# Will this change to a Trainium2 kernel pass its check?

The kernel runs 3 model parts in a row (ast, sdxl, stablelm) on the 8 cores of one Trainium2 chip. It is written with Tile and Bass and kept as a source tree under src/, which a build step joins into one file. The check builds it, runs it in the instruction-level simulator with the race detector on, and compares the outputs with a reference. The source before the change passes.

## The change

~~~diff
--- a/src/ast/attention.py
+++ b/src/ast/attention.py
@@ -29,7 +29,7 @@
     k.loaded(f"b_o{i}", nc.vector)
     m = k.dve.tick(nc.vector.tensor_tensor(p.xb[:, :WIDTH], p.x[:, :WIDTH], p.wide_of("b_o", i), op=ALU.add))
     tally, mark = p.got["mix"]
-    k.stream.window(20, (tally, mark))
+    k.stream.window(10, (tally, mark))
     tally.wait(nc.tensor, mark)
     return project(k, p, f"ast{i}_o", p.mix_in, CHUNKS, PIECES, k.arena.banks[0:2], m)
 
--- a/src/ast/layer.py
+++ b/src/ast/layer.py
@@ -4,7 +4,7 @@
 from src.common.attend import attend
 from src.common.consts import clear_qk, zero_row
 from src.common.dims import CORES, OWN
-def run(k, p, fillers, constants, sdxl):
+def run(k, p, fillers, constants, sdxl, after_share):
     nc = k.nc
     clear_qk(k, p.Q, p.K, p.V)
     loaded = k.loaded("x", nc.vector)
@@ -15,11 +15,11 @@
         x = p.x_in if i == 0 else p.x
         qkv(k, p, i, x, pieces, fillers.pop(0))
         p.ones = zero_row(k, p.Q)
-        attend(k, p, HEADS, window=60, filler=constants if i == 0 else None)
+        attend(k, p, HEADS, window=40, filler=constants if i == 0 else None)
         if i == 1:
             sdxl.load_wide(k, ("b_o",))
         pieces = out(k, p, i)
-        pieces = mlp(k, p, i, pieces, i == LAYERS - 1, fillers.pop(0))
+        pieces = mlp(k, p, i, pieces, i == LAYERS - 1, fillers.pop(0), *after_share if i == 1 else ())
     return pieces
 def gather(k, p, y0_all):
     k.dve.wait(k.nc.gpsimd, p.x_mark)
--- a/src/ast/mlp.py
+++ b/src/ast/mlp.py
@@ -1,7 +1,7 @@
 from src.ast.config import CHUNKS, EPS, OWN_BLOCKS, PIECES
 from src.common.dims import ALU, OWN
 from src.common.mlp import Mlp, Norm, biased, hidden, share
-def mlp(k, p, i, pieces, last, filler):
+def mlp(k, p, i, pieces, last, filler, after_share=lambda: None):
     cols = p.cols
     norm = Norm(CHUNKS, EPS, lambda c: cols.get(("g_m", i), c), lambda c: cols.get(("b_m", i), c), on_act=2, groups=(((0, 1), "pair"),))
     c = Mlp(
@@ -13,9 +13,10 @@
         wide=(f"b_down{i}", p.wide_of("b_down", i)),
         norm=norm,
         entry=lambda name, m: (f"ast{i}_up{m // CHUNKS}", m % CHUNKS, m % CHUNKS == CHUNKS - 1),
-        window=45,
+        window=40,
     )
     share(k, p, norm, p.x, pieces, filler)
+    after_share()
     xb_mark = biased(k, p, c)
     hidden(k, p, c)
     sibling(k, p, i)
@@ -48,7 +49,7 @@
         k.stream.release(f"ast{i}_down{j}", m)
     tally, mark = p.got["sum"]
     tally.wait(nc.tensor, mark)
-    k.stream.window(16, (tally, mark))
+    k.stream.window(8, (tally, mark))
     for (_, _, at, cols), bank in zip(PIECES, banks):
         part = slice(at, at + cols)
         ins = nc.tensor.matmul(bank.ap[:OWN, :cols], lhsT=k.ident[:OWN, :OWN], rhs=p.sums_in[:, part], start=False, stop=True)
--- a/src/common/arena.py
+++ b/src/common/arena.py
@@ -49,13 +49,13 @@
     q2=(21760, 3840),
     PTc=(39680, 3840),
     mix_tok=(27904, 2560),
-    hT_all=(6400, 15360),
-    sdxl_part=(21760, 15360),
+    hT_all=(49920, 7680),
+    sdxl_part=(21760, 7680),
     ast_hT=(39680, 2304),
     ast_hid=(41984, 4608),
     ast_part=(46592, 1536),
     ast_sums=(48128, 1536),
-    sums_in=(39680, 17920),
+    sums_in=(39680, 10240),
     hid=(57600, 7680),
     act0=(65280, 768),
     act1=(66048, 768),
--- a/src/common/attend.py
+++ b/src/common/attend.py
@@ -6,6 +6,7 @@
     att = Attention(k, heads, p)
     k.stream.window(window, p.got["v"])
     def after_unit(u):
+        ex.drain("k", "q", "v")
         k.act.wait(nc.gpsimd, k.act.at)
         ex.send("mix", mix_plan(heads, u, p.mixT, p.mix_in))
     ready_qk = [p.got["k"], p.got["q"], (k.pool, p.ones), (k.act, k.act.at)]
--- a/src/main.py
+++ b/src/main.py
@@ -1,16 +1,17 @@
 from src.schedule import run
 ALL = ("core_a", "core_b", "hbm")
+DIE = ("core_b", "hbm")
 def input_shard_spec():
     return {
         "ast_x": (ALL, None),
         "ast_w_up": (None, None, "hbm"),
         "ast_b_up": (None, "hbm"),
         "ast_w_down": (None, "hbm", None),
-        "sdxl_w_down": (ALL, None),
-        "sdxl_w_gate": (None, ALL),
-        "sdxl_w_up": (None, ALL),
-        "sdxl_b_gate": (ALL,),
-        "sdxl_b_up": (ALL,),
+        "sdxl_w_down": (DIE, None),
+        "sdxl_w_gate": (None, DIE),
+        "sdxl_w_up": (None, DIE),
+        "sdxl_b_gate": (DIE,),
+        "sdxl_b_up": (DIE,),
         "sdxl_w_ck": (None, ALL),
         "sdxl_w_cv": (None, ALL),
         "stablelm_w_q": (None, ALL),
--- a/src/schedule.py
+++ b/src/schedule.py
@@ -22,7 +22,7 @@
     a = ast_plan.Plan(k)
     s = sdxl_plan.Plan(k, a)
     q = lm_plan.Plan(k, s)
-    with section(k, "ast", also=(y0_all,)):
+    with section(k, "ast"):
         k.stream.add(stream_order(k, a, s, q))
         k.stream.window(2)
         a.cols.load(nc.sync)
@@ -43,12 +43,10 @@
         def constants():
             s.cols.turn(k.arena.banks[5])
             lm_plan.constants(k, q, *k.arena.banks[4:6])
-        pieces = ast.run(k, a, [warm, warm, lambda: memory.turn(k, s), keys_values], constants, s)
-        ast.gather(k, a, y0_all)
-        memory.send(k, s)
+        pieces = ast.run(k, a, [warm, warm, lambda: memory.turn(k, s), keys_values], constants, s, [lambda: memory.send(k, s)])
         s.load_wide(k, ("b_co", "b_down"))
     with section(k, "sdxl_attention", apart=(y0_all,)):
-        pieces = sdxl.attention(k, s, a.y0, pieces, a.x_mark)
+        pieces = sdxl.attention(k, s, a.y0, pieces, a.x_mark, lambda: ast.gather(k, a, y0_all))
         hand_over(k, y0_all, "y0", ranks=(0,))
     store(tc, outs[0], y0_all)
     with section(k, "sdxl"):
--- a/src/sdxl/config.py
+++ b/src/sdxl/config.py
@@ -1,8 +1,7 @@
 from src.common.heads import Heads
 WIDTH = 1280
 CHUNKS = 10
-OWN_HIDDEN = 640
-OWN_BLOCKS = 5
+OWN_BLOCKS = 10
 MEM = 128
 MEM_CHUNKS = 16
 OWN_KV = 160
--- a/src/sdxl/layer.py
+++ b/src/sdxl/layer.py
@@ -6,11 +6,12 @@
 from src.sdxl.cross_attention import cross
 from src.sdxl.mlp import mlp
 from src.sdxl.self_attention import out, qkv
-def attention(k, p, y0, pieces, x_mark):
+def attention(k, p, y0, pieces, x_mark, gather):
     p.x_mark = x_mark
     qkv(k, p, y0, pieces)
     p.ones = zero_row(k, p.Q)
-    attend(k, p, HEADS, window=90)
+    gather()
+    attend(k, p, HEADS, window=52)
     memory.clear_q2(k, p)
     return out(k, p, y0)
 def rest(k, p, pieces):
--- a/src/sdxl/mlp.py
+++ b/src/sdxl/mlp.py
@@ -1,8 +1,8 @@
-from src.common.dims import ALU, CORES, OWN, P
+from src.common.dims import ALU, OWN, P
 from src.common.heads import token_runs
 from src.common.mlp import Mlp, Norm, biased, hidden, share
 from src.sdxl.config import CHUNKS, EPS, OWN_BLOCKS, PIECES
-ORDER = (3, 4, 5, 0, 1, 2)
+ORDER = (2, 1, 0)
 def mlp(k, p, pieces):
     cols = p.cols
     norm = Norm(
@@ -11,7 +11,7 @@
         lambda c: cols.get("g_m", c),
         lambda c: cols.get("b_m", c),
         on_act=3,
-        groups=(((0, 1), "pair"), ((2, 3), "die"), ((4, 5, 6, 7), "far")),
+        groups=(((0, 1), "pair"), ((2, 3), "die")),
         lands_on=("q", "k", "v", "mix", "memory"),
     )
     c = Mlp(
@@ -22,7 +22,7 @@
         bias=lambda name, m: cols.get(f"b_{name}", m),
         wide=("sdxl_b_down", p.wide_of("b_down")),
         norm=norm,
-        entry=lambda name, m: (f"sdxl_{name}", m, m == OWN_BLOCKS - 1),
+        entry=lambda name, m: (f"sdxl_{name}{m // 5}", m % 5, m % 5 == 4),
         window=60,
     )
     share(k, p, norm, p.x, pieces)
@@ -32,47 +32,49 @@
     return collect(k, p, xb_mark)
 def partial(k, p):
     nc, banks = k.nc, k.arena.banks
-    w = k.stream.use("sdxl_down")
     n = 0
     for tb in ORDER:
         for _, _, at, cols in PIECES:
             bank = banks[n % 6]
             bank.claim(nc.tensor)
             for m in range(OWN_BLOCKS):
+                w = k.stream.use(f"sdxl_down{m // 5}")
                 lhsT = p.hid[:, m, tb * P : (tb + 1) * P]
-                ins = nc.tensor.matmul(bank.ap[:, :cols], lhsT=lhsT, rhs=w[:, m, at : at + cols], start=m == 0, stop=m == OWN_BLOCKS - 1)
+                ins = nc.tensor.matmul(bank.ap[:, :cols], lhsT=lhsT, rhs=w[:, m % 5, at : at + cols], start=m == 0, stop=m == OWN_BLOCKS - 1)
             eng, tally = ((nc.vector, k.dve), (nc.scalar, k.act))[n % 2]
             k.pe.wait(eng, k.pe.tick(ins))
             dst, src = p.part[:, tb, at : at + cols], bank.ap[:, :cols]
             tally.tick(nc.vector.tensor_copy(dst, src) if tally is k.dve else nc.scalar.copy(dst, src))
             bank.give(tally)
             n += 1
-        for slot in range(1, CORES):
-            if (OWN * slot + OWN - 1) // P == tb:
+        for slot in (3, 2, 1):
+            if OWN * slot // P == tb:
                 for tally in (k.dve, k.act):
                     tally.wait(nc.gpsimd, tally.at)
                 send_slot(k, p, slot)
-    k.stream.release("sdxl_down")
+    for i in range(2):
+        k.stream.release(f"sdxl_down{i}")
 def send_slot(k, p, slot):
     runs = token_runs(0, at=OWN * slot)
     moves = [(p.part[q : q + n, chunk, :], p.sums_in[row : row + n, slot, :]) for row, n, chunk, q in runs]
-    k.exchange.send("sums", lambda me, to: moves, distances=(slot,), ends=lambda d: "sums_far" if d > 3 else "sums_near")
+    k.exchange.send("sums", lambda me, to: moves, distances=(slot,), ends=lambda d: f"sums{d}")
 def collect(k, p, xb_mark):
     nc, ex, out = k.nc, k.exchange, []
-    far, near = ex.got("sums_far", 4), ex.got("sums_near", 3)
+    got = {slot: ex.got(f"sums{slot}", 1) for slot in (3, 2, 1)}
     for tally in (k.dve, k.act):
         tally.wait(nc.tensor, tally.at)
     banks = k.arena.banks[0:4]
-    for first, slots, got in ((True, (4, 5, 6, 7), far), (False, (1, 2, 3), near)):
-        got[0].wait(nc.tensor, got[1])
+    for slot in (0, 3, 2, 1):
+        if slot:
+            tally, mark = got[slot]
+            tally.wait(nc.tensor, mark)
         for (_, _, at, cols), bank in zip(PIECES, banks):
             part = slice(at, at + cols)
-            if first:
+            if slot == 0:
                 bank.claim(nc.tensor)
-                nc.tensor.matmul(bank.ap[:OWN, :cols], lhsT=k.ident[:OWN, :OWN], rhs=p.part[:OWN, 0, part], start=True, stop=False)
-            for s in slots:
-                ins = nc.tensor.matmul(bank.ap[:OWN, :cols], lhsT=k.ident[:OWN, :OWN], rhs=p.sums_in[:, s, part], start=False, stop=s == 3)
-            if not first:
+            rhs = p.sums_in[:, slot, part] if slot else p.part[:OWN, 0, part]
+            ins = nc.tensor.matmul(bank.ap[:OWN, :cols], lhsT=k.ident[:OWN, :OWN], rhs=rhs, start=slot == 0, stop=slot == 1)
+            if slot == 1:
                 k.pe.wait(nc.vector, k.pe.tick(ins))
                 k.dve.wait(nc.vector, xb_mark)
                 m = k.dve.tick(nc.vector.tensor_tensor(p.y1[:, part], bank.ap[:OWN, :cols], p.xb[:, part], op=ALU.add))
--- a/src/sdxl/plan.py
+++ b/src/sdxl/plan.py
@@ -1,9 +1,9 @@
 from src.common.arena import KEPT, KEPT_PLAN, SHARED, SHARED_PLAN
 from src.common.consts import Columns
-from src.common.dims import BF16, CORES, F32, HEAD, OWN, P, TOKENS, UNIT
+from src.common.dims import BF16, F32, HEAD, OWN, P, UNIT
 from src.common.stream import Entry, HalfEntry, Side, rows
 from src.common.tally import Slot
-from src.sdxl.config import CHUNKS, HEADS, MEM, MEM_CHUNKS, OWN_BLOCKS, OWN_HIDDEN, OWN_KV, WIDTH
+from src.sdxl.config import CHUNKS, HEADS, MEM, MEM_CHUNKS, OWN_BLOCKS, OWN_KV, WIDTH
 COLUMN_KEYS = ("g_a", "b_a", "g_c", "b_c", "g_m", "b_m", "b_gate", "b_up")
 WIDE_KEYS = ("b_o", "b_co", "b_down")
 def halves(k, key):
@@ -15,9 +15,10 @@
     out = [HalfEntry(f"sdxl_{key}", k.ins[f"sdxl_w_{key}"], CHUNKS, HEADS) for key in ("k", "q", "v")]
     for key in ("o", "cq", "co"):
         out += halves(k, key)
-    for key in ("gate", "up"):
-        out.append(Entry(f"sdxl_{key}", rows(k.ins[f"sdxl_w_{key}"], 0, CHUNKS), CHUNKS, OWN_HIDDEN))
-    out.append(Entry("sdxl_down", rows(k.ins["sdxl_w_down"], 0, OWN_BLOCKS), OWN_BLOCKS, WIDTH))
+    for i in range(2):
+        for key in ("gate", "up"):
+            out.append(Entry(f"sdxl_{key}{i}", rows(k.ins[f"sdxl_w_{key}"], 0, CHUNKS, 640 * i, 640), CHUNKS, 640))
+    out += [Entry(f"sdxl_down{i}", rows(k.ins["sdxl_w_down"], 5 * i, 5), 5, WIDTH) for i in range(2)]
     return out
 class Plan:
     def __init__(self, k, ast):
@@ -47,11 +48,11 @@
         self.PTc = a.shared("PTc", [P, 2 * CHUNKS, OWN], BF16)
         self.mix_tok = a.shared("mix_tok", [OWN, 2 * CHUNKS, HEAD], BF16)
         self.rec = a.kept("stats", [OWN, 2 * CHUNKS], F32, tag="sdxl_rec")
-        self.hT_all = a.shared("hT_all", [P, CORES, CHUNKS, OWN], BF16)
+        self.hT_all = a.shared("hT_all", [P, 4, CHUNKS, OWN], BF16)
         self.acts = [Slot(a.shared(f"act{i}", [P, UNIT], BF16)[:]) for i in range(2)]
-        self.hid = a.shared("hid", [P, OWN_BLOCKS, TOKENS], BF16)
-        self.part = a.shared("sdxl_part", [P, 6, WIDTH], BF16)
-        self.sums_in = a.put("sums_in", [OWN, CORES, WIDTH], BF16, SHARED + SHARED_PLAN["sums_in"][0] - 2 * WIDTH)
+        self.hid = a.shared("hid", [P, OWN_BLOCKS, 4 * OWN], BF16)
+        self.part = a.shared("sdxl_part", [P, 3, WIDTH], BF16)
+        self.sums_in = a.shared("sums_in", [OWN, 4, WIDTH], BF16)
     def wide_of(self, key):
         return self.wide[:, WIDE_KEYS.index(key), :]
     def columns(self, k):
--- a/src/stablelm/heads.py
+++ b/src/stablelm/heads.py
@@ -17,37 +17,42 @@
     k.warm(24, banks[7])
     for tally, mark in p.got["lm_h"]:
         tally.wait(nc.tensor, mark)
-    n = 0
-    for name, out in (("k", p.K), ("q", p.Q)):
-        for b in range(2):
-            bank, spun, turned = banks[n % 2], banks[2 + n % 2], p.turned[n % 2]
-            raw = p.raw[name][:, b, :POSITIONS]
-            k.pe.wait(nc.scalar, project(k, p, name, bank, b))
-            m = k.act.tick(nc.scalar.activation(raw, bank.ap[:, :POSITIONS], ACTF.Identity, bias=p.cols.get(f"b_{name}", b)))
-            bank.give(k.act)
-            k.act.wait(nc.tensor, m)
-            k.act.wait(nc.gpsimd, m)
-            spun.claim(nc.tensor)
-            ins = nc.tensor.matmul(spun.ap[:, :POSITIONS], lhsT=p.tables[:, :P], rhs=raw, start=True, stop=True)
-            k.pe.wait(nc.vector, k.pe.tick(ins))
-            if n >= 2:
-                k.dve.wait(nc.gpsimd, p.sums[n - 2])
-            t = turned[:, :POSITIONS]
-            m = k.pool.tick(nc.gpsimd.tensor_tensor(t, raw, p.cos[:, :POSITIONS], op=ALU.mult))
-            s = p.spun[n % 2][:, :POSITIONS]
-            k.dve.wait(nc.vector, k.dve.tick(nc.vector.tensor_tensor(s, spun.ap[:, :POSITIONS], p.sin[:, :POSITIONS], op=ALU.mult)))
-            spun.give(k.dve)
-            k.pool.wait(nc.vector, m)
-            for side in range(2):
-                rows = slice(side * HEAD, (side + 1) * HEAD)
-                k.dve.tick(nc.vector.tensor_tensor(out[:HEAD, 2 * b + side, :POSITIONS], t[rows], s[rows], op=ALU.add))
-            p.sums.append(k.dve.at)
-            n += 1
-def values(k, p):
+    lag = None
+    for n, (name, b) in enumerate((name, b) for name in ("k", "q") for b in range(2)):
+        bank, raw = banks[n % 2], p.raw[name][:, b, :POSITIONS]
+        k.pe.wait(nc.scalar, project(k, p, name, bank, b))
+        m = k.act.tick(nc.scalar.activation(raw, bank.ap[:, :POSITIONS], ACTF.Identity, bias=p.cols.get(f"b_{name}", b)))
+        bank.give(k.act)
+        if lag:
+            rotate(k, p, *lag)
+        lag = (n, name, b, raw, m)
+    return lag
+def rotate(k, p, n, name, b, raw, ready):
+    nc, spun, turned = k.nc, k.arena.banks[2 + n % 2], p.turned[n % 2]
+    k.act.wait(nc.tensor, ready)
+    k.act.wait(nc.gpsimd, ready)
+    spun.claim(nc.tensor)
+    ins = nc.tensor.matmul(spun.ap[:, :POSITIONS], lhsT=p.tables[:, :P], rhs=raw, start=True, stop=True)
+    k.pe.wait(nc.vector, k.pe.tick(ins))
+    if n >= 2:
+        k.dve.wait(nc.gpsimd, p.sums[n - 2])
+    t = turned[:, :POSITIONS]
+    m = k.pool.tick(nc.gpsimd.tensor_tensor(t, raw, p.cos[:, :POSITIONS], op=ALU.mult))
+    s = p.spun[n % 2][:, :POSITIONS]
+    k.dve.wait(nc.vector, k.dve.tick(nc.vector.tensor_tensor(s, spun.ap[:, :POSITIONS], p.sin[:, :POSITIONS], op=ALU.mult)))
+    spun.give(k.dve)
+    k.pool.wait(nc.vector, m)
+    for side in range(2):
+        rows, out = slice(side * HEAD, (side + 1) * HEAD), (p.K if name == "k" else p.Q)
+        k.dve.tick(nc.vector.tensor_tensor(out[:HEAD, 2 * b + side, :POSITIONS], t[rows], s[rows], op=ALU.add))
+    p.sums.append(k.dve.at)
+def values(k, p, lag):
     nc, banks = k.nc, k.arena.banks
     for b in range(2):
         bank = banks[4 + b]
         k.pe.wait(nc.scalar, project(k, p, "v", bank, b))
+        if b == 0:
+            rotate(k, p, *lag)
         k.act.tick(nc.scalar.activation(p.vT[:, b, :POSITIONS], bank.ap[:, :POSITIONS], ACTF.Identity, bias=p.cols.get("b_v", b)))
         bank.give(k.act)
     k.act.wait(nc.tensor, k.act.at)
--- a/src/stablelm/layer.py
+++ b/src/stablelm/layer.py
@@ -18,8 +18,7 @@
     for eng in (nc.scalar, nc.vector):
         k.pool.wait(eng, k.pool.at)
     residual(k, p)
-    qk(k, p)
-    values(k, p)
+    values(k, p, qk(k, p))
 def rest(k, p):
     k.act.wait(k.nc.tensor, k.act.at)
     attention(k, p)
--- a/src/stablelm/plan.py
+++ b/src/stablelm/plan.py
@@ -49,7 +49,7 @@
         self.anglesT = a.put("lm_anglesT", [32, 2, POSITIONS], BF16, scratch + 192)
     def columns(self, k):
         parts = [(key, k.ins[f"stablelm_{key}"][:]) for key in COLUMN_KEYS]
-        return Columns(k, "lm", KEPT + KEPT_PLAN["cols"][0] + 768, parts, SHARED + SHARED_PLAN["scratch"][0] + 512)
+        return Columns(k, "lm", KEPT + KEPT_PLAN["cols"][0] + 832, parts, SHARED + SHARED_PLAN["scratch"][0] + 512)
     def load_angles(self, k):
         queue = k.nc.sync
         for i, key in enumerate(("cos", "sin")):
~~~

## Review

The diff changes three entries in the plan table of src/common/arena.py: hT_all goes to 49920 and shrinks to 7680, sums_in shrinks to 10240, sdxl_part shrinks to 7680. Which tiles lie in the shared and kept regions at those offsets, and how large is each?

~~~text
$ cat -n src/common/arena.py | sed -n '1,80p'
1	from src.common.dims import BANK, BF16, F32, P
2	from src.common.tally import Slot
3	RING = 91 * 1024
4	KEPT = RING
5	KEPT_PLAN = dict(
6	    ident=(0, 256),
7	    cols=(256, 1024),
8	    wide=(1280, 9216),
9	    x=(10496, 5120),
10	    xb=(15616, 5120),
11	    xn=(20736, 2560),
12	    hT=(23296, 1920),
13	    mix_in=(25216, 1920),
14	    stats=(27136, 192),
15	    small=(27328, 64),
16	    nm2=(27392, 64),
17	    nmb=(27456, 64),
18	    recs=(27520, 64),
19	    onehot=(27584, 1024),
20	    nmc=(28608, 64),
21	    nmcT=(28672, 1152),
22	    kvc=(29824, 832),
23	    lm_tables=(30656, 512),
24	    lm_cos=(31168, 672),
25	    lm_sin=(31840, 672),
26	    lm_masks=(32512, 512),
27	    idle=(33024, 1024),
28	)
29	KEPT_BYTES = 34048
30	SHARED = KEPT + KEPT_BYTES
31	SHARED_PLAN = dict(
32	    qT=(0, 1920),
33	    kT=(1920, 1920),
34	    v=(3840, 2560),
35	    Q=(6400, 3840),
36	    K=(10240, 4608),
37	    V=(14848, 3840),
38	    PT0=(18688, 4608),
39	    PT1=(23296, 4608),
40	    mixT=(27904, 2304),
41	    mixn0=(30208, 384),
42	    mixn1=(30592, 384),
43	    scratch=(30976, 2304),
44	    KTc=(33280, 2560),
45	    Vc=(35840, 3840),
46	    sdxl_hT=(57600, 3840),
47	    mem=(62208, 4096),
48	    memT=(51968, 4096),
49	    q2=(21760, 3840),
50	    PTc=(39680, 3840),
51	    mix_tok=(27904, 2560),
52	    hT_all=(6400, 15360),
53	    sdxl_part=(21760, 15360),
54	    ast_hT=(39680, 2304),
55	    ast_hid=(41984, 4608),
56	    ast_part=(46592, 1536),
57	    ast_sums=(48128, 1536),
58	    sums_in=(39680, 17920),
59	    hid=(57600, 7680),
60	    act0=(65280, 768),
61	    act1=(66048, 768),
62	    lm_hT=(0, 12288),
63	    lm_xres=(12288, 1536),
64	    lm_mix_all=(13824, 10240),
65	    lm_q=(24064, 1344),
66	    lm_k=(25408, 1344),
67	    lm_t0=(26752, 1344),
68	    lm_t1=(28096, 1344),
69	    lm_spun0=(29440, 1344),
70	    lm_spun1=(30784, 1344),
71	    lm_Q=(32128, 2688),
72	    lm_K=(34816, 2688),
73	    lm_PT0=(37504, 1920),
74	    lm_PT1=(39424, 1920),
75	    lm_V=(41344, 1600),
76	    lm_mix=(42944, 1536),
77	    lm_mixT=(44480, 1280),
78	    lm_vT=(45760, 1344),
79	    lm_x_odd=(47104, 2560),
80	    lm_y=(49664, 1536),
~~~

The table puts the new hT_all at 49920 to 57600, over memT (51968 to 56064) and below hid at 57600; sums_in now ends at 49920; cols is 1024 bytes. Hazards so far: hT_all over memT, and the column tables after the lm offset moved from 768 to 832. From the diff in src/sdxl/plan.py: what are the sizes and places of the sdxl tiles and columns?

~~~text
$ cat -n src/sdxl/plan.py | sed -n '1,80p'
1	from src.common.arena import KEPT, KEPT_PLAN, SHARED, SHARED_PLAN
2	from src.common.consts import Columns
3	from src.common.dims import BF16, CORES, F32, HEAD, OWN, P, TOKENS, UNIT
4	from src.common.stream import Entry, HalfEntry, Side, rows
5	from src.common.tally import Slot
6	from src.sdxl.config import CHUNKS, HEADS, MEM, MEM_CHUNKS, OWN_BLOCKS, OWN_HIDDEN, OWN_KV, WIDTH
7	COLUMN_KEYS = ("g_a", "b_a", "g_c", "b_c", "g_m", "b_m", "b_gate", "b_up")
8	WIDE_KEYS = ("b_o", "b_co", "b_down")
9	def halves(k, key):
10	    w = k.ins[f"sdxl_w_{key}"]
11	    return [Entry(f"sdxl_{key}{i}", rows(w, 0, CHUNKS, 640 * i, 640), CHUNKS, 640) for i in range(2)]
12	def memory_weights(k):
13	    return [Entry(f"sdxl_{key}", rows(k.ins[f"sdxl_w_{key}"], 0, MEM_CHUNKS), MEM_CHUNKS, OWN_KV) for key in ("ck", "cv")]
14	def weights(k):
15	    out = [HalfEntry(f"sdxl_{key}", k.ins[f"sdxl_w_{key}"], CHUNKS, HEADS) for key in ("k", "q", "v")]
16	    for key in ("o", "cq", "co"):
17	        out += halves(k, key)
18	    for key in ("gate", "up"):
19	        out.append(Entry(f"sdxl_{key}", rows(k.ins[f"sdxl_w_{key}"], 0, CHUNKS), CHUNKS, OWN_HIDDEN))
20	    out.append(Entry("sdxl_down", rows(k.ins["sdxl_w_down"], 0, OWN_BLOCKS), OWN_BLOCKS, WIDTH))
21	    return out
22	class Plan:
23	    def __init__(self, k, ast):
24	        a = k.arena
25	        self.got = ast.got
26	        self.cols = self.columns(k)
27	        self.x = a.kept("x", [OWN, WIDTH], F32, tag="sdxl_x")
28	        self.xb = a.kept("xb", [OWN, WIDTH], F32, tag="sdxl_xb")
29	        self.y1 = a.kept("x", [OWN, WIDTH], BF16, tag="sdxl_y1")
30	        self.wide = a.kept("wide", [OWN, len(WIDE_KEYS), WIDTH], BF16, tag="sdxl_wide")
31	        self.h_pair, self.h_pair_read = a.shared("sdxl_hT", [P, 2, CHUNKS, OWN], BF16), None
32	        self.qT, self.kT = (a.shared(n, [P, CHUNKS // 2, 2 * OWN], BF16, tag=f"sdxl_{n}") for n in ("qT", "kT"))
33	        self.v = a.shared("v", [OWN, 2, WIDTH // 2], BF16, tag="sdxl_v")
34	        self.Q, self.K, self.V, self.PT, self.mixn, self.mix_in = ast.Q, ast.K, ast.V, ast.PT, ast.mixn, ast.mix_in
35	        self.maxima = ast.maxima
36	        self.mixT = a.shared("mixT", [P, 3 * UNIT], BF16, tag="sdxl_mixT")
37	        self.mem = a.shared("mem", [MEM, MEM_CHUNKS * P], BF16)
38	        self.memT = a.shared("memT", [P, MEM_CHUNKS, MEM], BF16)
39	        self.k_own = a.kept("kvc", [P, 2, MEM], BF16, tag="k_own")
40	        self.v_own = a.put("v_own", [MEM, OWN_KV], BF16, KEPT + KEPT_PLAN["kvc"][0] + 512)
41	        self.KTc = a.shared("KTc", [P, CHUNKS, MEM], BF16)
42	        self.Vc = a.shared("Vc", [MEM, 2 * CHUNKS, HEAD + 2], BF16)
43	        self.onehot = a.kept("onehot", [P, 4, P], BF16)
44	        self.q2 = a.shared("q2", [P, CHUNKS, 2, OWN], BF16)
45	        self.nmc = a.kept("nmc", [OWN, 2 * CHUNKS], BF16)
46	        self.nmcT = a.kept("nmcT", [P, 3, 2 * OWN], BF16)
47	        self.PTc = a.shared("PTc", [P, 2 * CHUNKS, OWN], BF16)
48	        self.mix_tok = a.shared("mix_tok", [OWN, 2 * CHUNKS, HEAD], BF16)
49	        self.rec = a.kept("stats", [OWN, 2 * CHUNKS], F32, tag="sdxl_rec")
50	        self.hT_all = a.shared("hT_all", [P, CORES, CHUNKS, OWN], BF16)
51	        self.acts = [Slot(a.shared(f"act{i}", [P, UNIT], BF16)[:]) for i in range(2)]
52	        self.hid = a.shared("hid", [P, OWN_BLOCKS, TOKENS], BF16)
53	        self.part = a.shared("sdxl_part", [P, 6, WIDTH], BF16)
54	        self.sums_in = a.put("sums_in", [OWN, CORES, WIDTH], BF16, SHARED + SHARED_PLAN["sums_in"][0] - 2 * WIDTH)
55	    def wide_of(self, key):
56	        return self.wide[:, WIDE_KEYS.index(key), :]
57	    def columns(self, k):
58	        parts = [(key, k.ins[f"sdxl_{key}"][:]) for key in COLUMN_KEYS]
59	        return Columns(k, "sdxl", KEPT + KEPT_PLAN["cols"][0] + 480, parts, SHARED + SHARED_PLAN["scratch"][0] + 256)
60	    def early_items(self, k):
61	        return [
62	            Side("mem", lambda: k.side("mem", self.mem[:], k.ins["sdxl_mem"][:, :]), 4096),
63	            *memory_weights(k),
64	        ]
65	    def load_wide(self, k, keys):
66	        k.dve.wait(k.nc.sync, k.dve.at)
67	        for key in keys:
68	            k.side(f"sdxl_{key}", self.wide_of(key), k.ins[f"sdxl_{key}"][:].partition_broadcast(OWN))
~~~

src/sdxl/plan.py line 7 names eight column keys, line 59 puts the table 480 bytes into cols and its staging 256 bytes into scratch. The diff doubles the gate and up shards, so these rows grow. The call to Columns on line 59 points to the class in src/common/consts.py: how many bytes do table and staging take, and what limits the rows?

~~~text
$ cat -n src/common/consts.py | sed -n '1,75p'
1	from src.common.dims import ACTF, ALU, BF16, F32, P
2	def identity(k):
3	    nc, ident = k.nc, k.ident
4	    m = k.pool.tick(nc.gpsimd.memset(ident[:], 1.0))
5	    k.pool.wait(nc.gpsimd, m)
6	    k.pool.tick(
7	        nc.gpsimd.affine_select(
8	            out=ident[:], in_=ident[:], pattern=[[1, P]], compare_op=ALU.is_equal, fill=0.0, base=0, channel_multiplier=-1
9	        )
10	    )
11	    k.ident_mark = k.pool.at
12	class Columns:
13	    def __init__(self, k, name, offset, parts, rows_at):
14	        self.k, self.name, self.parts, self.first = k, f"{name}_cols", parts, {}
15	        total, self.layer_cols = 0, {}
16	        for key, src in parts:
17	            n = src[0].shape[0] if isinstance(src, list) else src.shape[-1] // P
18	            self.first[key] = total
19	            self.layer_cols[key] = n // 2
20	            total += n
21	        assert total <= P
22	        self.total = total
23	        self.rows = k.arena.put(f"{name}_rows", [P, P], BF16, rows_at)
24	        self.cols = k.arena.put(f"{name}_cols", [P, total], F32, offset)
25	    def load(self, queue, keys=None):
26	        for key, src in self.parts:
27	            at = self.first[key]
28	            if keys is not None and key not in keys:
29	                continue
30	            if isinstance(src, list):
31	                self.k.side_by_half(self.name, [self.rows[at : at + src[0].shape[0], :]], [[s] for s in src], queue)
32	            else:
33	                n = src.shape[-1] // P
34	                self.k.side(self.name, self.rows[at : at + n, :], src.rearrange("(n p) -> n p", p=P), queue)
35	    def turn(self, bank):
36	        k, nc = self.k, self.k.nc
37	        k.loaded(self.name, nc.tensor)
38	        k.pool.wait(nc.tensor, k.ident_mark)
39	        bank.claim(nc.tensor)
40	        out = bank.ap.bitcast(BF16)[:, : self.total]
41	        m = k.pe.tick(nc.tensor.transpose(out, self.rows[: self.total, :], k.ident[: self.total, : self.total]))
42	        k.pe.wait(nc.vector, m)
43	        m = k.dve.tick(nc.vector.tensor_copy(self.cols[:], out))
44	        bank.give(k.dve)
45	        for eng in (nc.vector, nc.scalar):
46	            k.dve.wait(eng, m)
47	    def get(self, key, start=0, n=1):
48	        key, layer = key if key not in self.first else (key, 0)
49	        at = self.first[key] + layer * self.layer_cols[key] + start
50	        return self.cols[:, at : at + n]
51	def clear_qk(k, Q, K, V):
52	    nc = k.nc
53	    k.dve.tick(nc.vector.memset(Q[64:P], 0.0))
54	    k.dve.tick(nc.vector.memset(K[64:P], 0.0))
55	    k.dve.tick(nc.vector.memset(V[:, :, 64::66], 1.0))
56	    k.dve.wait(nc.scalar, k.dve.at)
57	    k.act.tick(nc.scalar.activation(K[64:65], K[64:65], ACTF.Copy, scale=0.0, bias=1.0))
58	def zero_row(k, Q):
59	    nc = k.nc
60	    k.pe.wait(nc.gpsimd, k.pe.at)
61	    k.pool.wait(nc.gpsimd, k.pool.at)
62	    return k.pool.tick(nc.gpsimd.memset(Q[64:65], 0.0))
~~~

The diff moves the lm table of src/stablelm/plan.py from 768 to 832 inside cols, which the arena table ends at 1024. Which keys and tiles does that plan hold, and do they fit behind the sdxl columns and beside the staging in scratch?

~~~text
$ cat -n src/stablelm/plan.py | sed -n '1,75p'
1	import numpy as np
2	from src.common.arena import KEPT, KEPT_PLAN, SHARED, SHARED_PLAN
3	from src.common.consts import Columns
4	from src.common.dims import ALU, BF16, CORES, F32, HEAD, P
5	from src.common.stream import Entry, rows
6	from src.common.tally import Slot, Tally
7	from src.stablelm.config import CHUNKS, HEADS, NEVER, OWN, OWN_COLS, PADDED, POSITIONS, ROTARY, WIDTH, Y_WIDTH
8	COLUMN_KEYS = ("g_a", "b_a", "b_q", "b_k", "b_v")
9	def weights(k):
10	    return [Entry(f"lm_{key}", rows(k.ins[f"stablelm_w_{key}"], 0, CHUNKS), CHUNKS, OWN_COLS) for key in ("k", "q", "v", "o")]
11	def tables():
12	    t = np.zeros((P, 2 * P), np.float32)
13	    for m in range(P):
14	        e = m % HEAD
15	        if e < ROTARY:
16	            t[m + ROTARY, m] = -1.0
17	        elif e < 2 * ROTARY:
18	            t[m - ROTARY, m] = 1.0
19	        t[e % ROTARY if e < 2 * ROTARY else ROTARY, P + m] = 1.0
20	    return t
21	class Plan:
22	    def __init__(self, k, sdxl):
23	        a = k.arena
24	        self.got, self.y1 = sdxl.got, sdxl.y1
25	        self.cols = self.columns(k)
26	        self.tables = a.kept("lm_tables", [P, 2 * P], BF16)
27	        self.cos, self.sin = a.kept("lm_cos", [P, PADDED], BF16), a.kept("lm_sin", [P, PADDED], BF16)
28	        self.masks = a.kept("lm_masks", [P, 2, P], BF16)
29	        self.hT = a.kept("hT", [P, CHUNKS, OWN], BF16, tag="lm_hT_own")
30	        self.hT_all = a.shared("lm_hT", [P, CORES, CHUNKS, OWN], BF16)
31	        self.mix_all = a.shared("lm_mix_all", [P, CORES, 2, POSITIONS], BF16)
32	        self.xres = a.shared("lm_xres", [P, 3, OWN_COLS], BF16)
33	        self.raw = {n: a.shared(f"lm_{n}", [P, 2, PADDED], BF16) for n in ("q", "k")}
34	        self.turned = [a.shared(f"lm_t{i}", [P, PADDED], F32) for i in range(2)]
35	        self.spun = [a.shared(f"lm_spun{i}", [P, PADDED], F32) for i in range(2)]
36	        self.Q, self.K = (a.shared(n, [P, HEADS, PADDED], BF16) for n in ("lm_Q", "lm_K"))
37	        self.vT = a.shared("lm_vT", [P, 2, PADDED], BF16)
38	        self.V = a.shared("lm_V", [P, 3, HEADS, HEAD + 2], BF16)
39	        self.mix = a.shared("lm_mix", [P, 3, HEADS, HEAD], BF16)
40	        self.PT = [Slot(a.shared(f"lm_PT{i}", [P, 3, POSITIONS], BF16)[:]) for i in range(2)]
41	        self.mixT = a.shared("lm_mixT", [P, 2, POSITIONS], BF16)
42	        self.x_odd = a.shared("lm_x_odd", [OWN, Y_WIDTH], BF16)
43	        self.y = a.shared("lm_y", [P, 3, OWN_COLS], BF16)
44	        self.nmb, self.recs = a.kept("nmb", [P, 4, 4], BF16, tag="lm_nmb"), sdxl.maxima[2]
45	        at = SHARED + SHARED_PLAN["lm_rows"][0]
46	        self.rows = [a.put(f"lm_rows{t}", [P, WIDTH], BF16, at + 2 * WIDTH * t) for t in range(3)]
47	        scratch = SHARED + SHARED_PLAN["scratch"][0] + 768
48	        self.angles = a.put("lm_angles", [P, 2, 3, ROTARY], BF16, scratch)
49	        self.anglesT = a.put("lm_anglesT", [32, 2, POSITIONS], BF16, scratch + 192)
50	    def columns(self, k):
51	        parts = [(key, k.ins[f"stablelm_{key}"][:]) for key in COLUMN_KEYS]
52	        return Columns(k, "lm", KEPT + KEPT_PLAN["cols"][0] + 768, parts, SHARED + SHARED_PLAN["scratch"][0] + 512)
53	    def load_angles(self, k):
54	        queue = k.nc.sync
55	        for i, key in enumerate(("cos", "sin")):
56	            src = k.ins[f"stablelm_{key}"]
57	            k.side("lm_angles", self.angles[:, i, 0:2, :], src[0 : 2 * P, :].rearrange("(c p) f -> p c f", p=P), queue)
58	            k.side("lm_angles", self.angles[: POSITIONS - 2 * P, i, 2, :], src[2 * P :, :], queue)
59	    def load_table(self, k):
60	        table = k.nc.inline_tensor(tables(), name="lm_table")
61	        k.loads["lm_table"] = Tally(k.tc, "load_lm_table")
62	        k.loads["lm_table"].tick(k.nc.gpsimd.dma_start(out=self.tables[:], in_=table[:]), 16)
63	def constants(k, p, bank_a, bank_b):
64	    nc, pool = k.nc, nc_pool(k)
65	    p.cols.turn(bank_a)
66	    k.loaded("lm_angles", nc.tensor)
67	    k.loaded("lm_table", nc.tensor)
68	    for i in range(2):
69	        bank = bank_b
70	        bank.claim(nc.tensor)
71	        out = bank.ap.bitcast(BF16)
72	        for c in range(3):
73	            n = min(P, POSITIONS - c * P)
74	            ins = nc.tensor.transpose(out[:ROTARY, c * P : c * P + n], p.angles[:n, i, c, :], k.ident[:n, :n])
75	        k.pe.wait(nc.vector, k.pe.tick(ins))
~~~

Columns.turn stages through the rows tiles, 256 bytes apart (offsets 256 and 512 in scratch), and line 21 caps the rows at 128; widths are still unread. Open: hT_all over memT, the earlier memory.send, the gather moved past the ast section, y0_all dropped from also. From the diff in src/schedule.py: where is y0_all placed, and which sections claim it?

~~~text
$ cat -n src/schedule.py | sed -n '1,80p'
1	from concourse import mybir
2	from src.ast import layer as ast
3	from src.ast import plan as ast_plan
4	from src.common.chip import rank_of
5	from src.common.consts import identity
6	from src.common.core import Core
7	from src.common.dims import BF16, TOKENS
8	from src.common.norm import NormBuffers
9	from src.common.section import hand_over, section
10	from src.sdxl import layer as sdxl
11	from src.sdxl import memory
12	from src.sdxl import plan as sdxl_plan
13	from src.stablelm import layer as lm
14	from src.stablelm import plan as lm_plan
15	from src.stablelm.config import BLOCKS
16	def run(tc, ins, outs):
17	    nc = tc.nc
18	    k = Core(tc, ins, outs)
19	    k.norm = NormBuffers(k)
20	    y0_all = nc.dram_tensor("y0_all", [TOKENS, 768], BF16)
21	    y1_all = nc.dram_tensor("y1_all", [TOKENS, 1280], BF16)
22	    a = ast_plan.Plan(k)
23	    s = sdxl_plan.Plan(k, a)
24	    q = lm_plan.Plan(k, s)
25	    with section(k, "ast", also=(y0_all,)):
26	        k.stream.add(stream_order(k, a, s, q))
27	        k.stream.window(2)
28	        a.cols.load(nc.sync)
29	        k.stream.window(16)
30	        s.cols.load(nc.sync)
31	        q.cols.load(nc.sync)
32	        q.load_angles(k)
33	        q.load_table(k)
34	        k.start_warm()
35	        identity(k)
36	        k.norm.start(k)
37	        memory.constants(k, s)
38	        def keys_values():
39	            memory.keys(k, s)
40	            memory.values(k, s)
41	        def warm():
42	            k.warm(8, k.arena.banks[5])
43	        def constants():
44	            s.cols.turn(k.arena.banks[5])
45	            lm_plan.constants(k, q, *k.arena.banks[4:6])
46	        pieces = ast.run(k, a, [warm, warm, lambda: memory.turn(k, s), keys_values], constants, s)
47	        ast.gather(k, a, y0_all)
48	        memory.send(k, s)
49	        s.load_wide(k, ("b_co", "b_down"))
50	    with section(k, "sdxl_attention", apart=(y0_all,)):
51	        pieces = sdxl.attention(k, s, a.y0, pieces, a.x_mark)
52	        hand_over(k, y0_all, "y0", ranks=(0,))
53	    store(tc, outs[0], y0_all)
54	    with section(k, "sdxl"):
55	        pieces = sdxl.rest(k, s, pieces)
56	    with section(k, "lm_heads", apart=(y1_all,)):
57	        lm.heads(k, q, pieces)
58	        sdxl.gather(k, s, y1_all)
59	        hand_over(k, y1_all, "y1", ranks=(0,))
60	    store(tc, outs[1], y1_all)
61	    with section(k, "lm_attention", apart=q.rows):
62	        lm.rest(k, q)
63	        for t in range(3):
64	            hand_over(k, q.rows[t], f"lm_y{t}", ranks=(0,))
65	        k.exchange.drain()
66	    for (first, n), rows in zip(BLOCKS, q.rows):
67	        store(tc, outs[2][first : first + n, :], rows)
68	    print("loads outside the windows:", k.stream.late)
69	def stream_order(k, a, s, q):
70	    items, early = a.items(k), s.early_items(k)
71	    def before(name, new):
72	        at = [e.name for e in items].index(name)
73	        items[at:at] = new
74	    before("ast1_k", early[:1])
75	    before("ast1_up0", early[1:])
76	    return items + sdxl_plan.weights(k) + lm_plan.weights(k)
77	def store(tc, out, src):
78	    for arm in tc.SwitchCoreId([mybir.EngineType.SP]):
79	        if rank_of(arm) == 0:
80	            tc.nc.sync.dma_start(out=out[:, :], in_=src[: out.shape[0], :])
~~~

The diff adds one ex.drain call, new tallies sums1 to sums3, and moves sends. Where in src/common are drain and lands_on used, and where are section and the windows defined?

~~~text
$ grep -rnE 'def |drain\(|lands_on|\.window\(' src/common
src/common/proj.py:2:def block_T(k, out, w, col, hT, chunks, n=OWN):
src/common/proj.py:6:def tokens_major(k, out, hT, w, chunks, col, cols, first=0, start=True, stop=True):
src/common/norm.py:3:    def __init__(self, k):
src/common/norm.py:11:    def start(self, k):
src/common/norm.py:13:def statistics(k, pieces, eps, again=0):
src/common/norm.py:30:def layer_norm(k, x, pieces, eps, blocks, gain, shift, banks, on_act, targets=None, out=None, cols=None, again=0, filler=None):
src/common/section.py:6:def section(k, name, apart=(), also=()):
src/common/section.py:18:def hand_over(k, tensor, name, ranks=range(CORES)):
src/common/arena.py:86:    def __init__(self, nc):
src/common/arena.py:95:    def put(self, name, shape, dtype, offset):
src/common/arena.py:99:    def kept(self, name, shape, dtype, tag=None):
src/common/arena.py:102:    def shared(self, name, shape, dtype, tag=None):
src/common/arena.py:105:    def _fit(self, name, shape, dtype, offset, size):
src/common/chip.py:10:def rank_of(arm):
src/common/chip.py:12:def place_of(arm, rank):
src/common/core.py:8:    def __init__(self, tc, ins, outs):
src/common/core.py:20:    def start_warm(self):
src/common/core.py:23:    def warm(self, n, bank):
src/common/core.py:31:    def side(self, name, out, in_, queue=None):
src/common/core.py:35:    def side_by_half(self, name, outs, halves, queue=None):
src/common/core.py:43:    def loaded(self, name, *engines):
src/common/stream.py:8:    def __init__(self, name, src, chunks, cols):
src/common/stream.py:15:    def __init__(self, name, w, chunks, heads):
src/common/stream.py:20:    def __init__(self, name, emit, size):
src/common/stream.py:23:    def __init__(self, k):
src/common/stream.py:29:    def add(self, items):
src/common/stream.py:34:    def use(self, name, eng=None):
src/common/stream.py:42:    def release(self, name, mark=None):
src/common/stream.py:44:    def window(self, kilobytes, *after):
src/common/stream.py:53:    def _next(self):
src/common/stream.py:80:    def _half(self, e, part, half):
src/common/stream.py:87:    def _step(self, moves, by_rank=False, loads=1):
src/common/stream.py:101:def rows(w, first, chunks, col=0, cols=None):
src/common/mlp.py:4:    def __init__(self, chunks, eps, gain, shift, on_act, groups, lands_on=(), **layer_norm):
src/common/mlp.py:6:        self.groups, self.lands_on, self.layer_norm = groups, lands_on, layer_norm
src/common/mlp.py:8:    def __init__(self, layer, chunks, blocks, gated, bias, wide, norm, entry, window):
src/common/mlp.py:12:def share(k, p, c, x, pieces, filler=None, buffer=None, blocks=None):
src/common/mlp.py:24:    if c.lands_on:
src/common/mlp.py:25:        ex.drain(*c.lands_on)
src/common/mlp.py:32:def biased(k, p, c):
(97 lines in all)
~~~

src/schedule.py puts y0_all in DRAM of 768 columns, claims it in the ast section through also and in sdxl_attention through apart, and hands it over by rank 0; share in src/common/mlp.py line 25 drains the lands_on names. Where are drain, got, send and the memory sends, over the whole of src/?

~~~text
$ grep -rnE 'drain\(|def send|def got|def _?sen|got\[|ex(change)?\.(send|got)\(|class Exchange|def gather|"memory"|\.memT|hT_all' src
src/sdxl/self_attention.py:21:    for tally, mark in [*p.h_ready, p.got["pair_a"]]:
src/sdxl/self_attention.py:31:    tally, mark = p.got["mix"]
src/sdxl/layer.py:18:def gather(k, p, y1_all):
src/sdxl/layer.py:20:    k.exchange.send("y1", lambda me, to: [(p.y1[:, :], y1_all[me * OWN : (me + 1) * OWN, :])] if to == 0 else [])
src/sdxl/layer.py:21:    k.exchange.got("y1", CORES)
src/sdxl/mlp.py:15:        lands_on=("q", "k", "v", "mix", "memory"),
src/sdxl/mlp.py:56:def send_slot(k, p, slot):
src/sdxl/mlp.py:59:    k.exchange.send("sums", lambda me, to: moves, distances=(slot,), ends=lambda d: "sums_far" if d > 3 else "sums_near")
src/sdxl/mlp.py:62:    far, near = ex.got("sums_far", 4), ex.got("sums_near", 3)
src/sdxl/mlp.py:67:        got[0].wait(nc.tensor, got[1])
src/sdxl/plan.py:38:        self.memT = a.shared("memT", [P, MEM_CHUNKS, MEM], BF16)
src/sdxl/plan.py:50:        self.hT_all = a.shared("hT_all", [P, CORES, CHUNKS, OWN], BF16)
src/sdxl/memory.py:29:        dst = p.memT[:, 8 * h : 8 * h + 8, :]
src/sdxl/memory.py:32:    p.memT_mark = k.act.at
src/sdxl/memory.py:36:    k.act.wait(nc.tensor, p.memT_mark)
src/sdxl/memory.py:41:                bank.ap[:rows, col : col + MEM], lhsT=w[:, c, col : col + rows], rhs=p.memT[:, c, :], start=c == 0, stop=c == MEM_CHUNKS - 1
src/sdxl/memory.py:54:        ins = nc.tensor.matmul(bank.ap[:, :OWN_KV], lhsT=p.memT[:, c, :], rhs=w[:, c, :], start=c == 0, stop=c == MEM_CHUNKS - 1)
src/sdxl/memory.py:61:def send(k, p):
src/sdxl/memory.py:63:    k.exchange.send("memory", lambda me, to: key_moves(p, me) + value_moves(p, me))
src/sdxl/memory.py:64:    p.got["memory"] = k.exchange.got("memory", 8)
src/sdxl/cross_attention.py:108:    tally, mark = p.got["memory"]
src/schedule.py:65:        k.exchange.drain()
src/common/arena.py:52:    hT_all=(6400, 15360),
src/common/mlp.py:15:    buffer = p.hT_all if buffer is None else buffer
src/common/mlp.py:25:        ex.drain(*c.lands_on)
src/common/mlp.py:29:    ex.send(c.groups[-1][1], to_slot, distances=list(names), ends=lambda d: names[d])
src/common/mlp.py:31:        p.got[name] = ex.got(name, sum(1 for s in slots if s))
src/common/mlp.py:43:        tally, mark = p.got[got]
src/common/mlp.py:60:                        rhs=p.hT_all[:, slots[0] : slots[-1] + 1, j, :],
src/common/exchange.py:6:class Exchange:
src/common/exchange.py:14:    def sent(self, name):
src/common/exchange.py:18:    def send(self, name, plan, distances=range(CORES), ends=None):
src/common/exchange.py:60:    def got(self, name, senders):
src/common/exchange.py:62:    def drain(self, *names):
src/common/attend.py:7:    k.stream.window(window, p.got["v"])
src/common/attend.py:10:        ex.send("mix", mix_plan(heads, u, p.mixT, p.mix_in))
src/common/attend.py:11:    ready_qk = [p.got["k"], p.got["q"], (k.pool, p.ones), (k.act, k.act.at)]
src/common/attend.py:16:    att.run(ready_qk, [p.got["v"]], after_unit)
src/common/attend.py:17:    p.got["mix"] = ex.got("mix", 8 * heads.slots)
src/common/qkv.py:15:        k.exchange.send(name, plan)
(65 lines in all)
~~~

The grep showed exchange.py holding send, got and drain; memory.send sends to all with got of 8, and cross_attention line 108 consumes it. Open: which semaphore does each send name use, sums1 to sums3 included, and what does drain do for the new drain("k","q","v") in after_unit?

~~~text
$ cat -n src/common/exchange.py | sed -n '1,80p'
1	from concourse import bass
2	from src.common.chip import ARMS, ENGINES, FAR, NEAR, place_of, rank_of
3	from src.common.dims import CORES
4	from src.common.tally import Tally
5	PORTS = 32
6	class Exchange:
7	    def __init__(self, k):
8	        self.k, self.nc = k, k.nc
9	        self.arrivals, self.departures = {}, {}
10	    def arrived(self, name):
11	        if name not in self.arrivals:
12	            self.arrivals[name] = Tally(self.k.tc, f"arrived_{name}")
13	        return self.arrivals[name]
14	    def sent(self, name):
15	        if name not in self.departures:
16	            self.departures[name] = Tally(self.k.tc, f"sent_{name}")
17	        return self.departures[name]
18	    def send(self, name, plan, distances=range(CORES), ends=None):
19	        ends = ends or (lambda d: name)
20	        for d in distances:
21	            self.arrived(ends(d))
22	        counts, idle = set(), []
23	        for arm in self.nc.gpsimd.switch_core_id(n=ARMS):
24	            me = rank_of(arm)
25	            transfers = []
26	            for mask, group in ((NEAR, range(0, 4)), (FAR, range(4, 8))):
27	                pieces = []
28	                for d in group:
29	                    if d not in distances:
30	                        continue
31	                    moves = plan(me, me ^ d)
32	                    end = dict(write_sem=self.arrived(ends(d)).sem, **place_of(arm, me ^ d))
33	                    moves = [m for src, dst in moves for m in cut(src, dst)]
34	                    if mask == FAR:
35	                        moves = moves[len(moves) // 2 :] + moves[: len(moves) // 2]
36	                    pieces += [([src], [bass.Dst(dst, **end)]) for src, dst in moves]
37	                if pieces:
38	                    transfers.append(bass.RemoteDMATransfer(dma_engine_mask=mask, pieces=pieces))
39	            if transfers:
40	                self.nc.gpsimd.remote_dma_fused(transfers, local_sem=self.sent(name).sem)
41	                counts.add(ENGINES * len(transfers))
42	            else:
43	                idle.append(rank_of(arm))
44	        assert len(counts) == 1, (name, counts)
45	        if idle:
46	            for arm in self.nc.gpsimd.switch_core_id(n=ARMS):
47	                if rank_of(arm) in idle:
48	                    self.nc.gpsimd.sem_inc(self.sent(name).sem, max(counts))
49	        self.sent(name).expect(counts.pop())
50	    def spread(self, name, src, slot):
51	        near = lambda d: name if d < 2 else f"{name}{d}"
52	        self.send(name, lambda me, to: [(src, slot(me))], distances=(0, 1, 2, 4, 6), ends=near)
53	        marks = [self.got(name, 2)]
54	        for d in (2, 4, 6):
55	            tally, mark = self.got(f"{name}{d}", 1)
56	            marks.append((tally, mark))
57	            tally.wait(self.nc.gpsimd, mark)
58	            self.send(f"{name}_on", lambda me, to, d=d: [(slot(me ^ d), slot(me ^ d))], distances=(1,))
59	        return marks + [self.got(f"{name}_on", 3)]
60	    def got(self, name, senders):
61	        return self.arrived(name), self.arrived(name).expect(ENGINES * senders)
62	    def drain(self, *names):
63	        for name, tally in self.departures.items():
64	            if not names or name in names:
65	                tally.wait(self.nc.gpsimd, tally.at)
66	def cut(src, dst):
67	    side = dst if "SB" in str(dst.space) else src
68	    first, n = side.start_partition(), side.shape[0]
69	    edges = [0] + [e for e in range(1, n) if (first + e) % PORTS == 0] + [n]
70	    return [(src[a:z], dst[a:z]) for a, z in zip(edges, edges[1:])]
~~~

From the grep, line 60 of src/common/mlp.py reads hT_all by slots and line 25 drains lands_on. Which slot and group order does share use after the cut to four slots, and what guards the peers' bytes?

~~~text
$ cat -n src/common/mlp.py | sed -n '1,80p'
1	from src.common.dims import ACTF, ALU, OWN, P
2	from src.common.norm import layer_norm
3	class Norm:
4	    def __init__(self, chunks, eps, gain, shift, on_act, groups, lands_on=(), **layer_norm):
5	        self.chunks, self.eps, self.gain, self.shift, self.on_act = chunks, eps, gain, shift, on_act
6	        self.groups, self.lands_on, self.layer_norm = groups, lands_on, layer_norm
7	class Mlp:
8	    def __init__(self, layer, chunks, blocks, gated, bias, wide, norm, entry, window):
9	        self.layer, self.chunks, self.blocks, self.gated = layer, chunks, blocks, gated
10	        self.bias, self.wide, self.groups, self.norm, self.entry, self.window = bias, wide, norm.groups, norm, entry, window
11	        self.width = chunks * P
12	def share(k, p, c, x, pieces, filler=None, buffer=None, blocks=None):
13	    nc, ex = k.nc, k.exchange
14	    sources = [(x[:, a:z], tally, mark) for a, z, tally, mark in pieces]
15	    buffer = p.hT_all if buffer is None else buffer
16	    out, sent = buffer[:, 0], ex.sent(c.groups[-1][1])
17	    for eng in (nc.vector, nc.scalar):
18	        sent.wait(eng, sent.at)
19	        if p.h_pair_read:
20	            p.h_pair_read[0].wait(eng, p.h_pair_read[1])
21	    p.h_ready = layer_norm(k, x, sources, c.eps, blocks or c.chunks, c.gain, c.shift, k.arena.banks[6:8], c.on_act, out=out, filler=filler, **c.layer_norm)
22	    for tally, mark in p.h_ready:
23	        tally.wait(nc.gpsimd, mark)
24	    if c.lands_on:
25	        ex.drain(*c.lands_on)
26	    src = out.rearrange("p c n -> p (c n)")
27	    names = {s: name for slots, name in c.groups for s in slots if s}
28	    to_slot = lambda me, to: [(src, buffer[:, me ^ to].rearrange("p c n -> p (c n)"))]
29	    ex.send(c.groups[-1][1], to_slot, distances=list(names), ends=lambda d: names[d])
30	    for slots, name in c.groups:
31	        p.got[name] = ex.got(name, sum(1 for s in slots if s))
32	def biased(k, p, c):
33	    k.loaded(c.wide[0], k.nc.vector)
34	    return k.dve.tick(k.nc.vector.tensor_tensor(p.xb[:, : c.width], p.x[:, : c.width], c.wide[1], op=ALU.add))
35	def hidden(k, p, c):
36	    nc, banks = k.nc, k.arena.banks
37	    unit = 0
38	    k.warm(5, banks[5])
39	    names = ("gate", "up") if c.gated else ("up",)
40	    for tally, mark in p.h_ready:
41	        tally.wait(nc.tensor, mark)
42	    for slots, got in c.groups:
43	        tally, mark = p.got[got]
44	        tally.wait(nc.tensor, mark)
45	        if slots is c.groups[-1][0]:
46	            k.stream.window(c.window, (tally, mark))
47	        n = len(slots)
48	        cols = slice(slots[0] * OWN, (slots[-1] + 1) * OWN)
49	        for m in range(c.blocks):
50	            out = p.hid[:, m, cols]
51	            for i, name in enumerate(names):
52	                bank = banks[(len(names) * unit + i) % 6]
53	                entry, block, last = c.entry(name, m)
54	                w = k.stream.use(entry)
55	                bank.claim(nc.tensor)
56	                for j in range(c.chunks):
57	                    ins = nc.tensor.matmul(
58	                        bank.ap[:, : n * OWN].rearrange("p (r n) -> p r n", r=n),
59	                        lhsT=w[:, j, block * P : (block + 1) * P],
60	                        rhs=p.hT_all[:, slots[0] : slots[-1] + 1, j, :],
61	                        start=j == 0,
62	                        stop=j == c.chunks - 1,
63	                    )
64	                mark = k.pe.tick(ins)
65	                if last and slots is c.groups[-1][0]:
66	                    k.stream.release(entry, mark)
67	                bias, src = c.bias(name, m), bank.ap[:, : n * OWN]
68	                if i == 0:
69	                    act = p.acts[unit % 2] if c.gated else None
70	                    k.pe.wait(nc.scalar, mark)
71	                    if c.gated:
72	                        act.claim(nc.scalar)
73	                    a = k.act.tick(nc.scalar.activation(act.ap[:, : n * OWN] if c.gated else out, src, ACTF.Gelu_apprx_tanh, bias=bias))
74	                    bank.give(k.act)
75	                else:
76	                    k.pe.wait(nc.vector, mark)
77	                    k.act.wait(nc.vector, a)
78	                    k.dve.tick(nc.vector.scalar_tensor_tensor(out, src, bias, act.ap[:, : n * OWN], ALU.add, ALU.mult))
79	                    bank.give(k.dve)
80	                    act.give(k.dve)
~~~

The diff drops y0_all from also in the ast section of src/schedule.py and moves the gather into a section with it apart. What do also and apart claim in src/common/section.py, and what does hand_over need?

~~~text
$ cat -n src/common/section.py | sed -n '1,45p'
1	from contextlib import contextmanager
2	from src.common.dims import CORES
3	from src.common.chip import ARMS, rank_of
4	from src.common.tally import Tally
5	@contextmanager
6	def section(k, name, apart=(), also=()):
7	    fin = Tally(k.tc, f"done_{name}")
8	    done = {(fin.sem, 1): [t[:] for t in [*k.arena.placed, *also] if t not in apart] + [k.arena.psum[:]]}
9	    k.section_done = done
10	    with k.tc.tile_critical(name=name, done=done):
11	        pool = k.nc.gpsimd
12	        for t in [*k.arena.placed, *also, *(t for t in apart if t not in k.arena.placed)]:
13	            pool.clobber_nop([pool.lower_ap(t[:])])
14	        yield
15	        for tally in (k.pe, k.act, k.dve, k.pool):
16	            tally.wait(pool, tally.at)
17	        pool.sem_inc(fin.sem, 1)
18	def hand_over(k, tensor, name, ranks=range(CORES)):
19	    nc, arrived = k.nc, k.exchange.arrived(name)
20	    fin = Tally(k.tc, f"handed_{name}")
21	    for arm in nc.gpsimd.switch_core_id(n=ARMS):
22	        if rank_of(arm) in ranks:
23	            nc.gpsimd.wait_ge(arrived.sem, arrived.at)
24	    nc.gpsimd.sem_inc(fin.sem, 1)
25	    k.section_done[fin.sem, 1] = [tensor[:]]
~~~

exchange.py lines 20 to 49 give one arrival semaphore per end name and a departure semaphore per send name, and lines 62 to 65 have drain waiting on departures on gpsimd; mlp.py lines 43 and 44 wait for each group's arrivals on the tensor engine. clobber_nop covers apart too. Open: who waits for the y0 departure and x_mark now, and who still touches Q, K, V, qT, kT at offsets 0 to 18688 once the other die may run ahead?

~~~text
$ grep -rnE 'self\.y0|x_mark|"y0"|y0[,\[]|[pl]\.(qT|kT|Q|K|V|PT)\b|drain\(|sent\(' src
src/sdxl/self_attention.py:7:def qkv(k, p, y0, pieces):
src/sdxl/self_attention.py:19:    share(k, p, norm, y0, pieces, lambda: k.warm(8, k.arena.banks[5]), buffer=p.h_pair, blocks=WRAP // 128)
src/sdxl/self_attention.py:28:    k.dve.wait(nc.vector, p.x_mark)
src/sdxl/self_attention.py:29:    k.dve.tick(nc.vector.tensor_tensor(p.xb[:, :WRAP], y0[:, :], bias[:, :WRAP], op=ALU.add))
src/sdxl/self_attention.py:30:    m = k.dve.tick(nc.vector.tensor_tensor(p.xb[:, WRAP:], y0[:, : WIDTH - WRAP], bias[:, WRAP:], op=ALU.add))
src/sdxl/self_attention.py:34:    ex.sent("y0").wait(nc.vector, ex.sent("y0").at)
src/sdxl/layer.py:9:def attention(k, p, y0, pieces, x_mark):
src/sdxl/layer.py:10:    p.x_mark = x_mark
src/sdxl/layer.py:11:    qkv(k, p, y0, pieces)
src/sdxl/layer.py:12:    p.ones = zero_row(k, p.Q)
src/sdxl/layer.py:19:    k.dve.wait(k.nc.gpsimd, p.x_mark)
src/sdxl/mlp.py:81:    p.x_mark = k.dve.at
src/sdxl/memory.py:18:    nc, banks, sums = k.nc, k.arena.banks, k.exchange.sent("sums")
src/sdxl/cross_attention.py:110:    k.exchange.sent("mix").wait(nc.vector, k.exchange.sent("mix").at)
src/schedule.py:51:        pieces = sdxl.attention(k, s, a.y0, pieces, a.x_mark)
src/schedule.py:52:        hand_over(k, y0_all, "y0", ranks=(0,))
src/schedule.py:65:        k.exchange.drain()
src/common/mlp.py:16:    out, sent = buffer[:, 0], ex.sent(c.groups[-1][1])
src/common/mlp.py:25:        ex.drain(*c.lands_on)
src/common/exchange.py:14:    def sent(self, name):
src/common/exchange.py:40:                self.nc.gpsimd.remote_dma_fused(transfers, local_sem=self.sent(name).sem)
src/common/exchange.py:48:                    self.nc.gpsimd.sem_inc(self.sent(name).sem, max(counts))
src/common/exchange.py:49:        self.sent(name).expect(counts.pop())
src/common/exchange.py:62:    def drain(self, *names):
src/common/attend.py:12:    ex.sent("mix").wait(nc.scalar, ex.sent("mix").at)
src/common/attend.py:23:        self.Q, self.K, self.V, self.mixT, self.PT, self.mixn = p.Q, p.K, p.V, p.mixT, p.PT, p.mixn
src/common/qkv.py:11:    for name, out in (("k", p.kT), ("q", p.qT)):
src/common/qkv.py:14:        plan = k_plan(s.heads, p.kT, p.K) if name == "k" else q_plan(s.heads, p.qT, p.Q)
src/common/qkv.py:32:                k.exchange.sent("v").wait(eng, k.exchange.sent("v").at)
src/common/qkv.py:46:    k.exchange.send("v", v_plan(s.heads, p.v, p.V))
src/common/qkv.py:63:            k.exchange.sent(name).wait(eng, k.exchange.sent(name).at)
src/common/residual.py:13:    p.x_mark = k.dve.at
src/ast/layer.py:9:    clear_qk(k, p.Q, p.K, p.V)
src/ast/layer.py:12:    p.x_mark = k.dve.tick(nc.vector.tensor_copy(p.x[:, :WIDTH], p.x_in[:]))
src/ast/layer.py:17:        p.ones = zero_row(k, p.Q)
src/ast/layer.py:25:    k.dve.wait(k.nc.gpsimd, p.x_mark)
src/ast/layer.py:26:    k.exchange.send("y0", lambda me, to: [(p.y0[:, :], y0_all[me * OWN : (me + 1) * OWN, :])] if to == 0 else [])
src/ast/layer.py:27:    k.exchange.got("y0", CORES)
src/ast/mlp.py:31:    ex.sent("sum").wait(nc.vector, ex.sent("sum").at)
src/ast/mlp.py:60:    p.x_mark = k.dve.at
(55 lines in all)
~~~

src/common/exchange.py lines 50 to 59 spread data over distances to all eight ranks, while the changed sdxl mlp only ties four. From the grep hit at line 108 of src/sdxl/cross_attention.py: which tiles, waits and readers stand in the cross attention, and does any lie in bytes 0 to 12288?

~~~text
$ cat -n src/sdxl/cross_attention.py | sed -n '50,125p'
50	    k.pe.wait(nc.scalar, k.pe.tick(ins))
51	    k.act.tick(nc.scalar.copy(p.nmcT[:count, g, :], out))
52	    bank.give(k.act)
53	    return k.act.at
54	def probs(k, p, g, mark):
55	    nc = k.nc
56	    first, count = GROUPS[g]
57	    k.act.wait(nc.tensor, mark)
58	    marks = []
59	    for half in range(count // 2):
60	        bank = k.arena.banks[2 + half]
61	        bank.claim(nc.tensor)
62	        for j in range(2):
63	            pair = first + 2 * half + j
64	            out = bank.ap[:, j * 2 * OWN : (j + 1) * 2 * OWN]
65	            nc.tensor.matmul(out, lhsT=p.KTc[:, pair, :], rhs=p.q2[:, pair].rearrange("p s n -> p (s n)"), start=True, stop=False)
66	            ins = nc.tensor.matmul(out, lhsT=p.onehot[:, pair - first, :], rhs=p.nmcT[:, g, :], start=False, stop=True)
67	        k.pe.wait(nc.scalar, k.pe.tick(ins))
68	        dst = p.PTc[:, 2 * first + 4 * half : 2 * first + 4 * half + 4, :].rearrange("p h n -> p (h n)")
69	        marks.append(k.act.tick(nc.scalar.activation(dst, bank.ap[:, : 4 * OWN], ACTF.Exp, scale=SCALE)))
70	        bank.give(k.act)
71	    return marks
72	def values(k, p, g, marks):
73	    nc = k.nc
74	    first, count = GROUPS[g]
75	    for half in range(count // 2):
76	        bank = k.arena.banks[4 + half]
77	        k.act.wait(nc.tensor, marks[half])
78	        bank.claim(nc.tensor)
79	        heads = slice(2 * first + 4 * half, 2 * first + 4 * half + 4)
80	        for j in range(4):
81	            h = heads.start + j
82	            ins = nc.tensor.matmul(bank.ap[:OWN, j * V_COLS : (j + 1) * V_COLS], lhsT=p.PTc[:, h, :], rhs=p.Vc[:, h, :V_COLS], start=True, stop=True)
83	        k.pe.wait(nc.vector, k.pe.tick(ins))
84	        src = bank.ap[:OWN, : 4 * V_COLS].rearrange("t (j e) -> t j e", j=4)
85	        rec = p.rec[:, heads]
86	        k.dve.wait(nc.vector, k.dve.tick(nc.vector.reciprocal(rec, src[:, :, HEAD])))
87	        wide = rec.unsqueeze(2).to_broadcast([OWN, 4, HEAD])
88	        k.dve.tick(nc.vector.tensor_tensor(p.mix_tok[:, heads, :], src[:, :, :HEAD], wide, op=ALU.mult))
89	        bank.give(k.dve)
90	    return k.dve.at
91	def turn(k, p, g, mark):
92	    nc, bank = k.nc, k.arena.banks[6]
93	    first, count = GROUPS[g]
94	    k.dve.wait(nc.tensor, mark)
95	    bank.claim(nc.tensor)
96	    out = bank.ap.bitcast(BF16)
97	    for j in range(count):
98	        src = p.mix_tok[:, 2 * (first + j) : 2 * (first + j) + 2, :].rearrange("t h e -> t (h e)")
99	        ins = nc.tensor.transpose(out[:, j * OWN : (j + 1) * OWN], src, k.ident[:OWN, :OWN])
100	    k.pe.wait(nc.scalar, k.pe.tick(ins))
101	    src = out[:, : count * OWN].rearrange("e (j t) -> e j t", j=count)
102	    k.act.tick(nc.scalar.copy(p.mix_in[:, first : first + count, :], src))
103	    bank.give(k.act)
104	def cross(k, p, pieces):
105	    nc = k.nc
106	    k.pool.wait(nc.tensor, k.pool.at)
107	    queries(k, p, pieces)
108	    tally, mark = p.got["memory"]
109	    tally.wait(nc.tensor, mark)
110	    k.exchange.sent("mix").wait(nc.vector, k.exchange.sent("mix").at)
111	    k.pe.wait(nc.scalar, k.pe.at)
112	    marks = [scores(k, p, n) for n in range(4)]
113	    rows = [maxima(k, p, 0, marks[1])]
114	    marks.append(scores(k, p, 4))
115	    done = [probs(k, p, 0, rows[0])]
116	    rows.append(maxima(k, p, 1, marks[3]))
117	    rows.append(maxima(k, p, 2, marks[4]))
118	    done.append(probs(k, p, 1, rows[1]))
119	    m = values(k, p, 0, done[0])
120	    done.append(probs(k, p, 2, rows[2]))
121	    turn(k, p, 0, m)
122	    m = values(k, p, 1, done[1])
123	    turn(k, p, 1, m)
124	    m = values(k, p, 2, done[2])
125	    k.loaded("sdxl_b_co", nc.vector)
~~~

The grep put the y0 departure wait at self_attention.py line 34, after the got["mix"] use of line 31; its output stopped at 40 of 55 lines, so later lines are unseen. Cross attention lines 50 to 125 read KTc, Vc, q2, PTc and mix_tok, none below byte 12288; queries was not read. Does the changed kernel pass the check?

## Verdict

1. The change cuts the sdxl MLP to four ranks, moves hT_all to 49920-57600, sends memory and gathers y0 at other times, and delays the lm rotation. 2. Bytes: sums_in is 39680 + 4*1280*2 = 49920 and ends where hT_all starts. hT_all overlaps memT (51968-56064); memT readers are the PE lines 41 and 54 of memory.py, and a peer's hT_all write needs the memory arrivals (cross_attention.py 108), whose send follows those reads. 3. KTc and Vc (33280-39680) lie below ast_hT at 39680, so the earlier memory writes miss the ast MLP tiles. 4. sdxl slot s begins at token 96s, in block 0, 1 or 2; ORDER (2, 1, 0) has written each slot's blocks before its send, and each of sums1 to sums3 has one sender and one use. 5. The y0 source is guarded by self_attention.py 34, emitted after the gather; y1_all already uses the apart and gather pattern. 6. The other die may now run ahead and spread into lm_hT (0-12288), but its cross attention follows the mix arrivals of all eight; the cross lines read touch nothing there. Open: queries and the lm readers were not read. 7. Rotation keeps its act, pool, dve and bank waits; banks alternate as before. Columns: the width of lm tables was not read, likely 38 columns, 832 + 152 = 984 below 1024. 8. Weighing most is item 6, judged likely closed.

Forecast: passes.

## The check

~~~text
tile_stack_ast_sdxl_stablelm.py: 37 modules, 2106 lines
Relative error of output 0 in the simulator: 3.789e-03
Relative error of output 1 in the simulator: 4.636e-03
Relative error of output 2 in the simulator: 4.658e-03
1 passed
~~~

## What the pass rests on

The kernel passed, so the verdict holds, though it proves no single cause. The sdxl column table grew to 80 columns of 4 bytes from byte 480 of cols, ending at 800, if the widths are as computed. The diff sets the lm table at 832. What offset line does the changed plan hold?

~~~text
$ cat -n src/stablelm/plan.py | sed -n '48,54p'
48	        self.angles = a.put("lm_angles", [P, 2, 3, ROTARY], BF16, scratch)
49	        self.anglesT = a.put("lm_anglesT", [32, 2, POSITIONS], BF16, scratch + 192)
50	    def columns(self, k):
51	        parts = [(key, k.ins[f"stablelm_{key}"][:]) for key in COLUMN_KEYS]
52	        return Columns(k, "lm", KEPT + KEPT_PLAN["cols"][0] + 832, parts, SHARED + SHARED_PLAN["scratch"][0] + 512)
53	    def load_angles(self, k):
54	        queue = k.nc.sync
~~~

Columns.get in src/common/consts.py hands out single columns of a table. Where in src/ are b_up and b_gate columns fetched, and by which table, so that an overlap at byte 768 of cols would meet a read after the lm table is turned?

~~~text
$ grep -rnE 'cols\.(get|turn)|b_up|OWN_BLOCKS =' src
src/main.py:8:        "ast_b_up": (None, "hbm"),
src/main.py:14:        "sdxl_b_up": (DIE,),
src/sdxl/self_attention.py:12:        lambda c: cols.get("g_a", c),
src/sdxl/self_attention.py:13:        lambda c: cols.get("b_a", c),
src/sdxl/config.py:4:OWN_BLOCKS = 10
src/sdxl/mlp.py:11:        lambda c: cols.get("g_m", c),
src/sdxl/mlp.py:12:        lambda c: cols.get("b_m", c),
src/sdxl/mlp.py:22:        bias=lambda name, m: cols.get(f"b_{name}", m),
src/sdxl/plan.py:7:COLUMN_KEYS = ("g_a", "b_a", "g_c", "b_c", "g_m", "b_m", "b_gate", "b_up")
src/sdxl/cross_attention.py:11:    g, b = (lambda c: cols.get("g_c", c)), (lambda c: cols.get("b_c", c))
src/schedule.py:44:            s.cols.turn(k.arena.banks[5])
src/ast/config.py:5:OWN_BLOCKS = 12
src/ast/layer.py:13:    p.cols.turn(k.arena.banks[0])
src/ast/mlp.py:6:    norm = Norm(CHUNKS, EPS, lambda c: cols.get(("g_m", i), c), lambda c: cols.get(("b_m", i), c), on_act=2, groups=(((0, 1), "pair"),))
src/ast/mlp.py:12:        bias=lambda name, m: cols.get(("b_up", i), m),
src/ast/plan.py:7:COLUMN_KEYS = ("g_a", "b_a", "g_m", "b_m", "b_up")
src/ast/attention.py:8:    norm = Norm(CHUNKS, EPS, lambda c: cols.get(("g_a", i), c), lambda c: cols.get(("b_a", i), c), on_act=2, groups=(((0, 1), "pair_a"),))
src/stablelm/inputs.py:18:        lambda c: cols.get("g_a", c),
src/stablelm/inputs.py:19:        lambda c: cols.get("b_a", c),
src/stablelm/plan.py:65:    p.cols.turn(bank_a)
src/stablelm/heads.py:24:        m = k.act.tick(nc.scalar.activation(raw, bank.ap[:, :POSITIONS], ACTF.Identity, bias=p.cols.get(f"b_{name}", b)))
src/stablelm/heads.py:56:        k.act.tick(nc.scalar.activation(p.vT[:, b, :POSITIONS], bank.ap[:, :POSITIONS], ACTF.Identity, bias=p.cols.get("b_v", b)))
~~~

Line 52 of src/stablelm/plan.py holds 832, and OWN_BLOCKS of sdxl is 10. schedule.py line 44 turns the sdxl columns before the lm table of stablelm/plan.py line 65, and sdxl/mlp.py line 22 reads b_up much later. Does putting the old offset back let the lm table cover the grown sdxl columns and fail the first read there?

The choice of byte 832 keeps the lm column table behind the grown sdxl table. Four-way shards give b_gate and b_up ten columns each, so the sdxl table runs from 480 to 480 + 4*80 = 800. At 768 the lm table starts on sdxl column (768 - 480)/4 = 72, which is b_up block 2, as b_up starts at column 70. The lm turn copies over it after the sdxl turn, so the DVE operation in hidden that adds the b_up bias of block 2 should find bytes last written through lm_cols.

~~~diff
--- a/src/stablelm/plan.py
+++ b/src/stablelm/plan.py
@@ -49,7 +49,7 @@
         self.anglesT = a.put("lm_anglesT", [32, 2, POSITIONS], BF16, scratch + 192)
     def columns(self, k):
         parts = [(key, k.ins[f"stablelm_{key}"][:]) for key in COLUMN_KEYS]
-        return Columns(k, "lm", KEPT + KEPT_PLAN["cols"][0] + 832, parts, SHARED + SHARED_PLAN["scratch"][0] + 512)
+        return Columns(k, "lm", KEPT + KEPT_PLAN["cols"][0] + 768, parts, SHARED + SHARED_PLAN["scratch"][0] + 512)
     def load_angles(self, k):
         queue = k.nc.sync
         for i, key in enumerate(("cos", "sin")):
~~~

Bad read: the simulator should stop in the sdxl section, likely at line 78 of src/common/mlp.py, where a read of sdxl_cols for b_up block 2 should be reported as potentially conflicting with lm_cols.

~~~text
tile_stack_ast_sdxl_stablelm.py: 37 modules, 2106 lines
E   concourse.bass_interp.WorkerFailure: Worker process crashed during simulation: 1 (exit code 1), 2 (exit code 1), 3 (exit code 1), 4 (exit code 1), 5 (exit code 1), 6 (exit code 1), 8 (exit code 1)
E   Worker 1 raised RuntimeError: Attempt to read data for sbuf tensor timed_kernel/sdxl_cols_128 (id: 41) accessed memory that's potentially conflicting with
E     - timed_kernel/lm_cols_158 (debug: Some(OpDebugInfo(OpDebugInfoData { op_name: None, tensorizer_id: None, filename: Some("tile_stack_ast_sdxl_stablelm.py"), lineno: Some(220), bass_funcname: Some("common_arena__Arena.put"), kernel_name: Some("test_tile_stack_ast_sdxl_stablelm:timed_kernel"), 
E    [len(self.mem_ids) = 101]
E   caused by RuntimeError: in instruction I-24057: OpDebugInfo(OpDebugInfoData { op_name: None, tensorizer_id: None, filename: Some("tile_stack_ast_sdxl_stablelm.py"), lineno: Some(728), bass_funcname: Some("common_mlp__hidden"), kernel_name: Some("test_tile_stack_ast_sdxl_stablelm:timed_kernel"), 
E   (The other workers' errors are in this exception's `raised`, and on stderr.)
1 failed
~~~

## Why

The changed kernel passed, and the one break bears out a single condition of that pass. In src/sdxl/plan.py sdxl_cols starts at byte 480 of cols; six keys of ten columns, with b_gate and b_up now ten each, make 80 columns of 4 bytes, so it ends at 800. The change starts lm_cols at 832. With 768 put back, the run failed in hidden of src/common/mlp.py: a read of sdxl_cols met memory potentially conflicting with lm_cols. The runs do not isolate the rest, such as hT_all over memT, the earlier memory send, the later y0 gather, the sums semaphores and the delayed rotation. To carry away: the reads of sdxl_cols held where lm_cols started past its end, and one failed where lm_cols, turned later, started inside it.

Read before the verdict: src/common/arena.py:1-80, src/sdxl/plan.py:1-80, src/common/consts.py:1-75, src/stablelm/plan.py:1-75, src/schedule.py:1-80, src/common/exchange.py:1-80, src/common/mlp.py:1-80, src/common/section.py:1-45, src/sdxl/cross_attention.py:50-125.
